# Will this change to a Trainium2 kernel pass its check?

The kernel runs 3 model parts in a row (ast, owsm, falcon3) on the 8 cores of one Trainium2 chip. It is written with Tile and Bass and kept as a source tree under src/, which a build step joins into one file. The check builds it, runs it in the instruction-level simulator with the race detector on, and compares the outputs with a reference. The source before the change passes.

## The change

~~~diff
--- a/src/ast/attend.py
+++ b/src/ast/attend.py
@@ -22,7 +22,9 @@
         out, mixed, root = sent(a)[part(h)[0], :, h // 2, :], mixed.rearrange("p (c t) -> p c t", c=8), root.rearrange("p (c t) -> p c t", c=8)
         done.append(s.dve.step(nc.vector.tensor_tensor(out, mixed, root, ALU.mult)))
         return done[-1]
-    Pipeline(s, tiles, part, finish).run({1: lambda: s.pe.wait(*project.values(s, l, relayed))})
+    values = project.Values(s, l, relayed)
+    values.part(0)
+    Pipeline(s, tiles, lambda t: t % 2 == 1, part, finish).run({1: lambda: values.part(1), 2: lambda: values.part(2), 3: values.ready})
     arrived, free = s.exchange.scatter(f"scatter_a{l}", got(a), sent(a), "R p s b t -> s p b (R t)", [done[-1]])
     s.free.give("send", free)
     return arrived
--- a/src/ast/config.py
+++ b/src/ast/config.py
@@ -1,8 +1,8 @@
 LAYERS, D, KT, FF = 2, 768, 6, 3072
 Q, HALF = 320, 40
 Q_TILES = ((0, 107), (107, 107), (214, 106))
-LOADS = [("a0up4", "a1qkv"), ("a1up5", "in3")]
+LOADS = [("a0down1", "a1up4"), ("in2", "out1")]
 EXCHANGES = ["gather_a0", "scatter_a0", "gather_a1", "scatter_a1", "y0"]
 TURN_BANKS, OUT_BANKS, BACK_BANKS, UP_BANKS, BIAS_BANK, WARM_BANK = (4, 5), (0, 1), (4, 5), (2, 3, 6, 7), 7, 6
-WARM_NORM, WARM_GATHER, WARM_SCATTER, WARM_FEED = 12, (8, 12), 8, 7
+WARM_NORM, WARM_GATHER, WARM_SCATTER, WARM_FEED = 10, (3, 2), 7, 6
 
--- a/src/ast/project.py
+++ b/src/ast/project.py
@@ -55,21 +55,26 @@
         src = a["hall"][:, 4 * i:4 * i + 4].rearrange("p c (k t) -> p k c t", k=KT)
         mark = s.pool.step(nc.gpsimd.tensor_copy(a["hallk"][:].rearrange("p k (c t) -> p k c t", c=C)[:, :, 4 * i:4 * i + 4], src))
     return mark
-def values(s, l, relayed):
-    nc, a, pe, w = s.nc, s.a, s.pe, s.stream.get(f"a{l}qkv")
-    pe.wait(relayed)
-    marks = []
-    for i, (b, n) in enumerate(((6, 2), (7, 2), (6, 1))):
+class Values:
+    def __init__(self, s, l, relayed):
+        self.s, self.l, self.relayed, self.marks = s, l, relayed, []
+    def part(self, i):
+        s, nc, a, pe = self.s, self.s.nc, self.s.a, self.s.pe
+        b, n, w = (6, 7, 6)[i], (2, 2, 1)[i], s.stream.get(f"a{self.l}qkv")
+        pe.wait(self.relayed)
         s.free.take(pe, of=[b])
         for j in range(n):
             t, out = 128 * (2 * i + j), a.bank(b, 384)[:, 192 * j:192 * j + 192]
             nc.tensor.matmul(out, a["ident"][:, 0:1].broadcast_to([128, 128]), a["vrow"][:], start=True, stop=False)
             for k in range(KT):
                 mm = nc.tensor.matmul(out, a["hallk"][:, k, t:t + 128], w[:, k, 384:576], start=False, stop=k == KT - 1)
+        used = pe.step(mm)
         line, copy = ((s.act, nc.scalar.copy), (s.dve, nc.vector.tensor_copy), (s.act, nc.scalar.copy))[i]
-        line.wait(pe.step(mm))
-        marks.append(line.step(copy(a["v"][:, 2 * i:2 * i + n, :].rearrange("p j c -> p (j c)"), a.bank(b, 192 * n))))
-        s.free.give(b, marks[-1])
-    s.stream.done(f"a{l}qkv", pe.last())
-    return marks
+        line.wait(used)
+        self.marks.append(line.step(copy(a["v"][:, 2 * i:2 * i + n, :].rearrange("p j c -> p (j c)"), a.bank(b, 192 * n))))
+        s.free.give(b, self.marks[-1])
+        if i == 2:
+            s.stream.done(f"a{self.l}qkv", used)
+    def ready(self):
+        self.s.pe.wait(*self.marks)
 
--- a/src/common/attention.py
+++ b/src/common/attention.py
@@ -5,7 +5,8 @@
     def __init__(self, q, k, v, nq, group, mix, root, ready, bias=None):
         self.q, self.k, self.v, self.nq, self.group, self.mix, self.root, self.ready, self.bias = q, k, v, nq, group, mix, root, ready, bias
 class Pipeline:
-    def __init__(self, s, tiles, part, finish):
+    def __init__(self, s, tiles, on_dve, part, finish):
+        self.on_dve, self.open = on_dve, []
         self.s, self.nc, self.tiles, self.part, self.finish = s, s.nc, tiles, part, finish
         self.top, self.exp, self.root, self.turned, self.copied, self.mixed = ([None] * len(tiles) for _ in range(6))
     def small(self, t, kind):
@@ -42,7 +43,7 @@
         self.turned[t] = s.pe.step(mm)
         s.dve.wait(self.exp[t])
         self.root[t] = s.dve.step(nc.vector.reciprocal(s.a["roots"][0:n, t:t + 1], self.small(t, 1)))
-        line = s.dve if t % 3 == 2 else s.act
+        line = s.dve if self.on_dve(t) else s.act
         line.wait(self.turned[t], *([self.mixed[t - 2]] if t >= 2 else []))
         copy = nc.scalar.copy if line is s.act else nc.vector.tensor_copy
         self.copied[t] = line.step(copy(s.a["probt"][:, t % 2, :, 0:n], out))
@@ -62,10 +63,8 @@
             mm = nc.tensor.matmul(s.a.bank(b, 512)[:, at:at + x.nq], x.v(j), s.a["probt"][:, t % 2, j, 0:x.nq], start=j == 0, stop=j == 4)
         self.mixed[t] = s.pe.step(mm)
         if t + 1 == len(self.tiles) or self.tiles[t + 1].group != x.group:
-            done = self.close(x, self.mixed[t], rooted if len(banks) == 2 else self.mixed[t])
-            for b in banks:
-                s.free.give(b, done)
-    def close(self, x, mixed, rooted):
+            self.open.append((x, self.mixed[t], rooted if len(banks) == 2 else self.mixed[t], banks))
+    def close(self, x, mixed, rooted, banks):
         s, g = self.s, x.group
         rows, n = self.part(g)
         b, at = x.root
@@ -74,17 +73,20 @@
         s.free.take(s.act, of=[("rootb", g % 2)])
         s.dve.wait(s.act.step(self.nc.scalar.copy(root, s.a.bank(b, 512)[rows, at + x.nq - n:at + x.nq])), mixed)
         done = self.finish(g, s.a.bank(x.mix[0], n)[rows], root)
-        s.free.give(("rootb", g % 2), done)
-        return done
+        for name in (("rootb", g % 2), *banks):
+            s.free.give(name, done)
     def run(self, hooks):
         n = len(self.tiles)
         for t in range(n + 3):
             if t < n:
                 self.scores(t)
+            while self.open:
+                self.close(*self.open.pop())
             if t in hooks:
                 hooks[t]()
             if 0 <= t - 2 < n:
                 self.turn(t - 2)
             if 0 <= t - 3 < n:
                 self.mix(t - 3)
+        self.close(*self.open.pop())
 
--- a/src/owsm/attend.py
+++ b/src/owsm/attend.py
@@ -18,7 +18,8 @@
     def finish(g, mixed, root):
         t = 1 + 128 * (g % 5)
         return s.dve.step(nc.vector.tensor_tensor(a["mixn"][part(g)[0], t:t + 128], mixed, root, ALU.mult))
-    Pipeline(s, tiles, part, finish).run({1: lambda: s.pe.wait(*project.values(s, relayed))} | hooks)
+    values = project.Values(s, relayed)
+    Pipeline(s, tiles, lambda t: t % 3 != 0, part, finish).run({0: lambda: values.part(0), 1: lambda: values.part(1), 3: values.ready} | hooks)
     m = a["mixn"][:]
     windows = bass.AP(tensor=m.tensor, offset=m.offset, ap=[list(m.ap[0]), [T, 8], [1, WIN]])
     recv = a["recv"][:].rearrange("p (r t) -> p r t", r=8)[:, :, 0:WIN]
--- a/src/owsm/config.py
+++ b/src/owsm/config.py
@@ -1,11 +1,11 @@
 D, KT, XT = 1024, 8, 6
 TAPS, MERGE_TAPS = 5, 3
 WIN, EDGE = 82, 3
-LOADS = ("oqkv", "merge1", "up1")
+LOADS = ("mdown2", "fdown3")
 EXCHANGES = ["gather_o", "edges", "scatter_o"]
 TURN_BANKS, UNIT_BANKS, GATE_BANKS, UNIT_TURN_BANKS, BIAS_BANK = (4, 5), (2, 3), (0, 1), (6, 7), 7
 CONV_BANKS, LOC_BANKS, ATT_BANKS, MERGE_BANKS = (0, 1), (2, 3), (4, 5), ((6, 7), (0, 1))
 FLIP_BANKS = (2, 3)
 SUM_BANKS, BACK_BANKS, UP_BANKS, WARM_BANK = (2, 3), (4, 5), (0, 1, 6, 7), 4
-WARM_NORM, WARM_MLP = 12, 7
+WARM_NORM, WARM_MLP = 9, 6
 
--- a/src/owsm/layer.py
+++ b/src/owsm/layer.py
@@ -1,9 +1,8 @@
 from src.owsm import attend, edges, local, merge, mlp, norm, output, project, unit
 from src.owsm.config import LOADS
 def attention(s, after, clean, y0):
-    s.stream.allow(LOADS[0], *after)
     got, hloc = norm.run(s, after)
-    s.stream.allow(LOADS[1], got)
+    s.stream.allow(LOADS[0], got)
     x_ready = norm.residual(s, after)
     folded, biases = project.prepare(s)
     cleared = project.clear(s)
@@ -17,7 +16,7 @@
     s.dve.wait(clean, s.toeplitz)
     extended = []
     arrived = attend.run(s, ready, relayed, {6: lambda: extended.append(edges.extend(s, edges_got))})
-    s.stream.allow(LOADS[2], arrived)
+    s.stream.allow(LOADS[1], arrived)
     y0.arrive()
     return arrived, extended[0], x_ready
 def branches(s, arrived, extended, x_ready, taps):
--- a/src/owsm/plan.py
+++ b/src/owsm/plan.py
@@ -9,7 +9,7 @@
     return [Piece(f"{name}{i}", [128, 4, 1024], [(ALL, src[:, i])]) for i in order]
 def pieces(ins):
     qkv = [((ALL, i), ins["owsm_w_" + n][:, :].rearrange("(k p) n -> p k n", p=128)) for i, n in enumerate("qkv")]
-    return (by_columns(ins, "in", "in", (2, 3, 0, 1)) + [Piece("oqkv", [128, 3, 8, 128], qkv)] + by_columns(ins, "out", "out", range(2))
+    return ([Piece("oqkv", [128, 3, 8, 128], qkv)] + by_columns(ins, "in", "in", (2, 3, 0, 1)) + by_columns(ins, "out", "out", range(2))
             + by_columns(ins, "oo", "o", range(2)) + by_rows(ins, "merge", "merge", (2, 3, 0, 1)) + by_columns(ins, "mup", "mup", range(4))
             + by_rows(ins, "mdown", "mdown", range(4)))
 def rows(ins):
--- a/src/owsm/project.py
+++ b/src/owsm/project.py
@@ -51,20 +51,25 @@
         src = a["hall"][:, 4 * i:4 * i + 4].rearrange("p c (k t) -> p k c t", k=XT)
         mark = s.pool.step(nc.gpsimd.tensor_copy(a["hallk"][:].rearrange("p k (c t) -> p k c t", c=C)[:, :, 4 * i:4 * i + 4], src))
     return mark
-def values(s, relayed):
-    nc, a, pe, w = s.nc, s.a, s.pe, s.stream.get("oqkv")
-    pe.wait(relayed)
-    marks = []
-    for b, j0, n in ((6, 0, 4), (7, 4, 1)):
+class Values:
+    def __init__(self, s, relayed):
+        self.s, self.relayed, self.marks = s, relayed, []
+    def part(self, i):
+        s, nc, a, pe = self.s, self.s.nc, self.s.a, self.s.pe
+        (b, j0, n), w = ((6, 0, 4), (7, 4, 1))[i], s.stream.get("oqkv")
+        pe.wait(self.relayed)
         s.free.take(pe, of=[b])
         for j in range(n):
             t, out = 128 * (j0 + j), a.bank(b, 512)[:, 128 * j:128 * j + 128]
             nc.tensor.matmul(out, a["ident"][:, 0:1].broadcast_to([128, 128]), a["vrow"][:, 0:128], start=True, stop=False)
             for k in range(XT):
                 mm = nc.tensor.matmul(out, a["hallk"][:, k, t:t + 128], w[:, V, k, :], start=False, stop=k == XT - 1)
-        s.act.wait(pe.step(mm))
-        marks.append(s.act.step(nc.scalar.copy(a["v"][:, j0:j0 + n, 0:128], a.bank(b, 128 * n).rearrange("p (j f) -> p j f", j=n))))
-        s.free.give(b, marks[-1])
-    s.stream.done("oqkv", pe.last())
-    return marks
+        used = pe.step(mm)
+        s.act.wait(used)
+        self.marks.append(s.act.step(nc.scalar.copy(a["v"][:, j0:j0 + n, 0:128], a.bank(b, 128 * n).rearrange("p (j f) -> p j f", j=n))))
+        s.free.give(b, self.marks[-1])
+        if i == 1:
+            s.stream.done("oqkv", used)
+    def ready(self):
+        self.s.pe.wait(*self.marks)
 
--- a/src/schedule.py
+++ b/src/schedule.py
@@ -72,7 +72,6 @@
             mark = owsm_layer.branches(s, *marks, made)
         with section(s, "hidden", [y1.done()]):
             got = falcon_norm.send(s, mark)
-            s.stream.allow("fdown3", got)
             y1.send([got])
             res = down.residual(s, y1.rows, y1.got)
             hid = hidden.run(s, falcon_norm.gain(s, got))
~~~

## Review

The change defers the attention close, splits the value projection into parts, and moves weight-load gates in LOADS and the piece oqkv in owsm/plan.py. First question: which files make up src/, so that the stream, free and engine-line code can be located?

~~~text
$ wc -l src/*
    1 src/NAME
   28 src/ast/attend.py
    7 src/ast/config.py
   43 src/ast/feed.py
   22 src/ast/ffn.py
   13 src/ast/layer.py
   36 src/ast/norm.py
   15 src/ast/output.py
   26 src/ast/plan.py
   74 src/ast/project.py
  206 src/build.py
   56 src/common/arena.py
   89 src/common/attention.py
   15 src/common/consts.py
   18 src/common/exchange.py
   34 src/common/fold.py
   14 src/common/hidden.py
    3 src/common/matmul.py
   40 src/common/norm.py
   38 src/common/order.py
   12 src/common/section.py
   31 src/common/setup.py
   25 src/common/softmax.py
   17 src/common/state.py
   40 src/common/stream.py
   47 src/common/tokens.py
   52 src/common/vectors.py
    7 src/common/warm.py
    3 src/falcon3/config.py
   41 src/falcon3/down.py
   22 src/falcon3/hidden.py
   39 src/falcon3/mlp.py
   37 src/falcon3/norm.py
   12 src/falcon3/plan.py
    9 src/main.py
   25 src/owsm/attend.py
   10 src/owsm/config.py
   32 src/owsm/edges.py
   35 src/owsm/ffn.py
   26 src/owsm/layer.py
   29 src/owsm/local.py
   40 src/owsm/merge.py
   43 src/owsm/mlp.py
   39 src/owsm/norm.py
   18 src/owsm/output.py
   30 src/owsm/plan.py
   21 src/owsm/positions.py
   69 src/owsm/project.py
   10 src/owsm/taps.py
   47 src/owsm/unit.py
   84 src/schedule.py
 1730 total
~~~

The listing shows 1730 lines in src/, with src/common/stream.py at 40 lines and src/common/attention.py at 89. How does stream.py place weight pieces into slots, and what do allow, get and done do in it?

~~~text
$ cat -n src/common/stream.py | sed -n '1,40p'
1	from src.common import arena
2	from src.common.order import Loads
3	LANES = 3
4	class Piece:
5	    def __init__(self, name, shape, parts):
6	        self.name, self.shape, self.parts = name, shape, parts
7	        self.bytes = arena.size(shape, arena.BF)
8	class Stream:
9	    def __init__(self, tc, sp, pe, touch, pieces):
10	        self.nc, self.sp, self.pe, self.touch, self.pieces = tc.nc, sp, pe, touch, pieces
11	        self.lanes = [Loads(tc, f"lane{i}") for i in range(LANES)]
12	        self.index = {p.name: i for i, p in enumerate(pieces)}
13	        self.next, self.limit, self.gates, self.used, self.tile, self.landed = 0, 0, {}, [], {}, {}
14	        at, live = arena.RING, []
15	        for i, p in enumerate(pieces):
16	            if at + p.bytes > arena.END:
17	                at = arena.RING
18	            p.at, at = at, at + p.bytes
19	            p.need = max((j + 1 for j, q in live if q.at < p.at + p.bytes and p.at < q.at + q.bytes), default=0)
20	            live = [(j, q) for j, q in live if j >= p.need] + [(i, p)]
21	    def allow(self, last, *marks):
22	        self.gates[self.limit] = marks
23	        self.limit = self.index[last] + 1
24	        self.run()
25	    def run(self):
26	        while self.next < self.limit and self.pieces[self.next].need <= len(self.used):
27	            p, lane = self.pieces[self.next], self.lanes[self.next % LANES]
28	            self.sp.wait(lane.all(), *self.gates.pop(self.next, ()), *self.used[p.need - 1:p.need] if p.need else ())
29	            t = self.tile[p.name] = self.touch(self.nc.alloc_sbuf_tensor_at("w_" + p.name, p.shape, arena.BF, offset=p.at))
30	            for where, src in p.parts:
31	                lane.start(self.nc.sync.dma_start(out=t[where], in_=src))
32	            self.landed[p.name] = lane.all()
33	            self.next += 1
34	    def get(self, name, *lines):
35	        for line in lines or (self.pe,):
36	            line.wait(self.landed[name])
37	        return self.touch(self.tile[name])
38	    def done(self, name, mark):
39	        self.used += [mark] * (self.index[name] + 1 - len(self.used))
40	        self.run()
~~~

The listing shows src/common/attention.py at 89 lines, holding the Pipeline that the change rewrites. Which waits and bank takes do scores, turn, mix and close hold before the change?

~~~text
$ cat -n src/common/attention.py | sed -n '1,80p'
1	from concourse import mybir
2	ALU, ACT, AX = mybir.AluOpType, mybir.ActivationFunctionType, mybir.AxisListType
3	SCORES, TURN, MIX = ((0, 1), (2, 3)), (4, 5), (6, 7)
4	class Tile:
5	    def __init__(self, q, k, v, nq, group, mix, root, ready, bias=None):
6	        self.q, self.k, self.v, self.nq, self.group, self.mix, self.root, self.ready, self.bias = q, k, v, nq, group, mix, root, ready, bias
7	class Pipeline:
8	    def __init__(self, s, tiles, part, finish):
9	        self.s, self.nc, self.tiles, self.part, self.finish = s, s.nc, tiles, part, finish
10	        self.top, self.exp, self.root, self.turned, self.copied, self.mixed = ([None] * len(tiles) for _ in range(6))
11	    def small(self, t, kind):
12	        n = self.tiles[t].nq
13	        return self.s.a["small"][0:n, 3 * t + kind:3 * t + kind + 1]
14	    def prob(self, t):
15	        return self.s.a["prob"][0:self.tiles[t].nq, t % 3]
16	    def scores(self, t):
17	        s, nc, x = self.s, self.nc, self.tiles[t]
18	        s.pe.wait(*x.ready)
19	        s.free.take(s.pe, of=SCORES[t % 2])
20	        out = s.a.bank(SCORES[t % 2][0], 320, 2)[0:x.nq]
21	        for i in range(2):
22	            mm = nc.tensor.matmul(out[:, i, :], x.q, x.k[:, 320 * i:320 * i + 320], start=True, stop=True)
23	        s.dve.wait(s.pe.step(mm), *([self.exp[t - 2]] if x.bias is not None and t >= 2 else []))
24	        if x.bias is None:
25	            src, sign = out, 1.0
26	            self.top[t] = s.dve.step(nc.vector.tensor_reduce(self.small(t, 0), out, AX.XY, ALU.max, negate=True))
27	        else:
28	            src, sign = s.a["biased"][0:x.nq, t % 2, :].rearrange("q (i r) -> q i r", i=2), -1.0
29	            bias = x.bias.rearrange("q (i r) -> q i r", i=2)
30	            self.top[t] = s.dve.step(nc.vector.tensor_tensor_reduce(src, out, bias, -1.0, 3.0e38, ALU.add, ALU.min, self.small(t, 0)))
31	        s.act.wait(self.top[t], *([self.turned[t - 3]] if t >= 3 else []))
32	        self.exp[t] = s.act.step(nc.scalar.activation(self.prob(t).rearrange("q (i r) -> q i r", i=2), src, ACT.Exp, bias=self.small(t, 0), scale=sign, accum_out=self.small(t, 1)))
33	        for b in SCORES[t % 2]:
34	            s.free.give(b, self.exp[t] if x.bias is None else self.top[t])
35	    def turn(self, t):
36	        s, nc, n, b = self.s, self.nc, self.tiles[t].nq, TURN[t % 2]
37	        s.pe.wait(self.exp[t])
38	        s.free.take(s.pe, of=[b])
39	        out = s.a.bank_bf(b, 640).rearrange("p (j q) -> p j q", j=5)[:, :, 0:n]
40	        for j in range(5):
41	            mm = nc.tensor.transpose(out[:, j, :], self.prob(t)[:, 128 * j:128 * j + 128], s.a["ident"][0:n, 0:n])
42	        self.turned[t] = s.pe.step(mm)
43	        s.dve.wait(self.exp[t])
44	        self.root[t] = s.dve.step(nc.vector.reciprocal(s.a["roots"][0:n, t:t + 1], self.small(t, 1)))
45	        line = s.dve if t % 3 == 2 else s.act
46	        line.wait(self.turned[t], *([self.mixed[t - 2]] if t >= 2 else []))
47	        copy = nc.scalar.copy if line is s.act else nc.vector.tensor_copy
48	        self.copied[t] = line.step(copy(s.a["probt"][:, t % 2, :, 0:n], out))
49	        s.free.give(b, self.copied[t])
50	    def mix(self, t):
51	        s, nc, x = self.s, self.nc, self.tiles[t]
52	        banks = sorted({x.mix[0], x.root[0]})
53	        if t == 0 or self.tiles[t - 1].group != x.group:
54	            s.free.take(s.pe, of=banks)
55	        s.pe.wait(self.root[t])
56	        b, at = x.root
57	        mm = nc.tensor.matmul(s.a.bank(b, 512)[:, at:at + x.nq], s.a["roots"][0:x.nq, t:t + 1].broadcast_to([x.nq, 128]), s.a["ident"][0:x.nq, 0:x.nq], start=True, stop=True)
58	        rooted = s.pe.step(mm)
59	        s.pe.wait(self.copied[t])
60	        b, at = x.mix
61	        for j in range(5):
62	            mm = nc.tensor.matmul(s.a.bank(b, 512)[:, at:at + x.nq], x.v(j), s.a["probt"][:, t % 2, j, 0:x.nq], start=j == 0, stop=j == 4)
63	        self.mixed[t] = s.pe.step(mm)
64	        if t + 1 == len(self.tiles) or self.tiles[t + 1].group != x.group:
65	            done = self.close(x, self.mixed[t], rooted if len(banks) == 2 else self.mixed[t])
66	            for b in banks:
67	                s.free.give(b, done)
68	    def close(self, x, mixed, rooted):
69	        s, g = self.s, x.group
70	        rows, n = self.part(g)
71	        b, at = x.root
72	        root = s.a["rootb"][rows, g % 2, 0:n]
73	        s.act.wait(rooted)
74	        s.free.take(s.act, of=[("rootb", g % 2)])
75	        s.dve.wait(s.act.step(self.nc.scalar.copy(root, s.a.bank(b, 512)[rows, at + x.nq - n:at + x.nq])), mixed)
76	        done = self.finish(g, s.a.bank(x.mix[0], n)[rows], root)
77	        s.free.give(("rootb", g % 2), done)
78	        return done
79	    def run(self, hooks):
80	        n = len(self.tiles)
~~~

The listing shows src/common/order.py at 38 lines, likely the home of step, wait, give and take. What do these do, and what happens on a take of a name that was given or never given?

~~~text
$ cat -n src/common/order.py | sed -n '1,38p'
1	class Line:
2	    def __init__(self, tc, eng, name):
3	        self.eng, self.sem, self.n, self.seen = eng, tc.alloc_semaphore(name), 0, {}
4	    def step(self, inst):
5	        inst.then_inc(self.sem, 1)
6	        self.n += 1
7	        return self, self.n
8	    def last(self):
9	        return self, self.n
10	    def wait(self, *marks):
11	        for by, n in marks:
12	            if n > self.seen.get(by, 0):
13	                self.eng.wait_ge(by.sem, n)
14	                self.seen[by] = n
15	class Loads:
16	    def __init__(self, tc, name):
17	        self.sem, self.n = tc.alloc_semaphore(name), 0
18	    def start(self, dma):
19	        dma.then_inc(self.sem, 16)
20	        self.n += 16
21	    def all(self):
22	        return self, self.n
23	class Arrival:
24	    def __init__(self, handle):
25	        self.handle, self.sem, self.n = handle, handle.sem, 0
26	    def add(self, n):
27	        self.n += n
28	        return self, self.n
29	class Credits:
30	    def __init__(self):
31	        self.users = {}
32	    def take(self, *lines, of):
33	        for name in of:
34	            marks = self.users.pop(name, ())
35	            for line in lines:
36	                line.wait(*marks)
37	    def give(self, name, *marks):
38	        self.users[name] = [*self.users.get(name, ()), *marks]
~~~

In order.py lines 32-38 a take pops what was given so far, so a take built before its give finds no mark and does not wait. In stream.py lines 14-20 pieces go round a ring from arena.RING to arena.END, and need guards only against older pieces. Gates hold only allow's marks. Which tensors lie where in arena.py, and can any tensor lie inside the ring?

~~~text
$ cat -n src/common/arena.py | sed -n '1,56p'
1	from concourse import mybir
2	BF, F32 = mybir.dt.bfloat16, mybir.dt.float32
3	BASE, END = 16512, 229344
4	P, T, C = 128, 80, 8
5	def size(shape, dtype):
6	    n = 1
7	    for d in shape[1:]:
8	        n *= d
9	    return -(-n * (2 if dtype == BF else 4) // 32) * 32
10	def plan(entries, at):
11	    out = {}
12	    for name, shape, dtype in entries:
13	        out[name] = (at, shape, dtype)
14	        at += size(shape, dtype)
15	    return out, at
16	FIXED, AT = plan([
17	    ("ident", [P, P], BF), ("flip", [P, P], BF), ("cols", [P, 384], F32), ("cols16", [P, 32], BF), ("rows", [P, 1024], BF), ("qrows", [P, 640], BF),
18	    ("stats", [P, 64], F32), ("small", [P, 64], F32), ("roots", [P, 16], BF), ("rootb", [P, 2, 320], BF), ("biases", [P, 16], F32), ("x", [P, 1024], F32), ("y_bf", [P, 1024], BF),
19	    ("xhat", [P, 1024], BF), ("xmine", [P, 8 * T], BF), ("hmine", [P, 8, T], BF), ("yt", [P, 8, T], BF), ("hall", [P, C, 6 * T], BF), ("send", [P, 672], BF),
20	    ("recv", [P, C * 84], BF), ("vrow", [P, 192], BF), ("hidt", [P, 24, T], BF), ("spare", [P, 640], BF),
21	], BASE)
22	ATTEND, ATTEND_END = plan([
23	    ("hallk", [P, 6, C * T], BF), ("qt", [P, 2, 640], BF), ("kt", [P, 2, 640], BF), ("v", [P, 5, 192], BF), ("prob", [P, 3, 640], BF), ("probt", [P, 2, 5, P], BF),
24	], AT)
25	OWSM, OWSM_END = plan([
26	    ("hloc", [P, 8, T], BF), ("aext", [P, 8, 82], BF), ("uext", [P, 8, 86], BF), ("edge", [P, 2, 40], BF), ("edges", [P, 10, 2, 40], BF),
27	    ("valid", [P, 96], BF), ("pick", [P, 2, 96], BF), ("gated", [P, 8, 82], BF), ("pair", [P, 16, 82], BF), ("merged", [P, 16, T], BF),
28	    ("taps", [P, 40, P], BF), ("mtaps", [P, 48, P], BF),
29	], ATTEND_END)
30	OVER = [
31	    plan([("raw", [P, 2, P], F32)], FIXED["hidt"][0]), plan([("u32", [P, 1024], F32)], FIXED["hidt"][0]), plan([("biased", [P, 2, 640], F32)], FIXED["hidt"][0]),
32	    plan([("mixn", [P, 672], BF)], FIXED["send"][0]), plan([("toeplitz", [P, 2, 1152], BF)], OWSM["pair"][0]), plan([("hankel", [P, 2, 1152], BF)], OWSM["mtaps"][0] + 7680),
33	    plan([("stage", [P, 3, P], BF)], OWSM["gated"][0]),
34	    plan([("fall", [P, C, 8 * T], BF), ("fh", [P, 16, 96], BF), ("fsilu", [P, 2, 384], F32), ("fhid", [P, 8, 96], BF)], ATTEND["hallk"][0]),
35	    plan([("fpart", [P, 2048], BF), ("fgot", [P, C, 256], BF), ("fres", [P, 256], BF), ("ffin", [P, 256], BF), ("fout", [P, C, 256], BF)], OWSM["taps"][0]),
36	]
37	RING = OWSM_END
38	PLAN = FIXED | ATTEND | OWSM
39	for over, _ in OVER:
40	    PLAN = PLAN | over
41	assert FIXED["hidt"][0] + size([P, 1280], F32) <= AT and OVER[-2][1] <= ATTEND_END and OVER[-1][1] <= OWSM_END
42	class Arena:
43	    def __init__(self, tc):
44	        self.nc = tc.nc
45	        self.slab = self.nc.alloc_sbuf_tensor("arena", [P, (END - self.nc.sbuf_base) // 2 - 64], BF)
46	        self.psum = self.nc.alloc_psum_tensor("banks", [P, 8, 512], F32)
47	        self.t = {name: self.nc.alloc_sbuf_tensor_at(name, shape, dtype, offset=at) for name, (at, shape, dtype) in PLAN.items()}
48	        self.touched = {}
49	    def __getitem__(self, name):
50	        return self.touch(self.t[name])
51	    def touch(self, tensor):
52	        return self.touched.setdefault(tensor.name, tensor)
53	    def bank(self, b, width, n=1):
54	        return self.psum[:, b:b + n, 0:width] if n > 1 else self.psum[:, b, 0:width]
55	    def bank_bf(self, b, width):
56	        return self.psum[:, b, 0:width // 2].bitcast(BF)
~~~

The arena lines put the ring after OWSM_END, so no tensor of PLAN lies in it. Which pieces, shapes and order does ast/plan.py give to the stream?

~~~text
$ cat -n src/ast/plan.py | sed -n '1,26p'
1	from src.ast.config import D, FF, KT, LAYERS
2	from src.common.stream import Piece
3	ALL = slice(None)
4	def pieces(ins):
5	    out = []
6	    for l in range(LAYERS):
7	        parts = [((ALL, ALL, slice(192 * i, 192 * i + 192)), ins["ast_w_" + n][l].rearrange("(k p) n -> p k n", p=128)) for i, n in enumerate("qkv")]
8	        out.append(Piece(f"a{l}qkv", [128, KT, 576], parts))
9	        wo = ins["ast_w_o"][l].rearrange("(g r) n -> r g n", g=4)
10	        out.append(Piece(f"a{l}oA", [128, 4, D], [(ALL, wo[0:128])]))
11	        out.append(Piece(f"a{l}oB", [128, 4, D], [(slice(64, 128), wo[128:192])]))
12	        up = ins["ast_w_up"][l].rearrange("(k p) n -> p k n", p=128)
13	        out += [Piece(f"a{l}up{i}", [128, KT, 512], [(ALL, up[:, :, 512 * i:512 * i + 512])]) for i in range(6)]
14	        down = ins["ast_w_down"][l].rearrange("(i k p) n -> p i k n", p=128, k=4)
15	        out += [Piece(f"a{l}down{i}", [128, 4, D], [(ALL, down[:, i])]) for i in range(6)]
16	    return out
17	def names(n):
18	    return [f"a{l}b_{n}" for l in range(LAYERS)]
19	def rows(ins):
20	    up = ins["ast_b_up"][:, :].rearrange("l (r f) -> (l r) f", f=1024)
21	    return [(0, names("up"), FF // 1024, up, 0), (6, names("o"), 1, ins["ast_b_o"][:, :], 0), (8, names("down"), 1, ins["ast_b_down"][:, :], 0)]
22	def projection_rows(ins):
23	    return [(0, names(n), 1, ins["ast_b_" + n][:, :], 192 * i) for i, n in enumerate("qkv")]
24	def columns(ins):
25	    return [([f"a{l}{n}" for l in range(LAYERS)], ins["ast_" + n][:, :].rearrange("l (k f) -> (l k) f", f=128)) for n in ("g_a", "b_a", "g_m", "b_m")]
26	BIAS16 = ("a0b_a", LAYERS * KT)
~~~

In attention.py lines 64-67 the mix banks were given back inside mix, where the new code gives them in close, called from run. Which pieces, shapes and order does owsm/plan.py add, before oqkv is moved to the front?

~~~text
$ cat -n src/owsm/plan.py | sed -n '1,30p'
1	from src.common.stream import Piece
2	from src.owsm.config import MERGE_TAPS, TAPS
3	ALL = slice(None)
4	def by_columns(ins, name, key, order):
5	    src = ins["owsm_w_" + key][:, :].rearrange("(k p) n -> p k n", p=128)
6	    return [Piece(f"{name}{i}", [128, 8, 512], [(ALL, src[:, :, 512 * i:512 * i + 512])]) for i in order]
7	def by_rows(ins, name, key, order):
8	    src = ins["owsm_w_" + key][:, :].rearrange("(i k p) n -> p i k n", p=128, k=4)
9	    return [Piece(f"{name}{i}", [128, 4, 1024], [(ALL, src[:, i])]) for i in order]
10	def pieces(ins):
11	    qkv = [((ALL, i), ins["owsm_w_" + n][:, :].rearrange("(k p) n -> p k n", p=128)) for i, n in enumerate("qkv")]
12	    return (by_columns(ins, "in", "in", (2, 3, 0, 1)) + [Piece("oqkv", [128, 3, 8, 128], qkv)] + by_columns(ins, "out", "out", range(2))
13	            + by_columns(ins, "oo", "o", range(2)) + by_rows(ins, "merge", "merge", (2, 3, 0, 1)) + by_columns(ins, "mup", "mup", range(4))
14	            + by_rows(ins, "mdown", "mdown", range(4)))
15	def rows(ins):
16	    out, r = [], 10
17	    for n in ("in", "mup", "o", "out", "merge", "mdown"):
18	        src = ins["owsm_b_" + n][:].rearrange("(r f) -> r f", f=1024)
19	        out.append((r, ["b_" + n], src.shape[0], src, 0))
20	        r += src.shape[0]
21	    return out
22	def projection_rows(ins):
23	    return [(2, ["b_" + n], 1, ins["owsm_b_" + n][:].rearrange("(r f) -> r f", r=1), 128 * i) for i, n in enumerate("qkv")]
24	def columns(ins):
25	    return [([n], ins["owsm_" + n][:].rearrange("(k f) -> k f", f=128)) for n in ("g_a", "b_a", "g_g", "b_g", "g_s", "b_s", "g_m", "b_m")]
26	BIAS16 = ("b_a", 8)
27	def taps(ins):
28	    return [([f"tap{j}" for j in range(TAPS)], ins["owsm_taps"][:, :].rearrange("j (k f) -> (j k) f", f=128))]
29	def merge_taps(ins):
30	    return [([f"mtap{j}" for j in range(MERGE_TAPS)], ins["owsm_merge_taps"][:, :].rearrange("j (k f) -> (j k) f", f=128))]
~~~

Stream line 39 marks each unfilled earlier piece used, so order of done matters once oqkv precedes in2. In owsm/layer.py, does unit use in2 before or after attend finishes oqkv?

~~~text
$ cat -n src/owsm/layer.py | sed -n '1,26p'
1	from src.owsm import attend, edges, local, merge, mlp, norm, output, project, unit
2	from src.owsm.config import LOADS
3	def attention(s, after, clean, y0):
4	    s.stream.allow(LOADS[0], *after)
5	    got, hloc = norm.run(s, after)
6	    s.stream.allow(LOADS[1], got)
7	    x_ready = norm.residual(s, after)
8	    folded, biases = project.prepare(s)
9	    cleared = project.clear(s)
10	    unit_marks, gate = unit.project(s, hloc)
11	    centred = unit.centre(s, unit_marks)
12	    ready = project.keys_and_queries(s, got, folded, biases, cleared)
13	    relayed = project.relay(s, got)
14	    own = unit.turn(s, centred)
15	    edges_got = edges.gather(s, [*own, gate], clean)
16	    y0.send(after)
17	    s.dve.wait(clean, s.toeplitz)
18	    extended = []
19	    arrived = attend.run(s, ready, relayed, {6: lambda: extended.append(edges.extend(s, edges_got))})
20	    s.stream.allow(LOADS[2], arrived)
21	    y0.arrive()
22	    return arrived, extended[0], x_ready
23	def branches(s, arrived, extended, x_ready, taps):
24	    loc = local.run(s, extended, taps)
25	    att = output.run(s, arrived)
26	    return mlp.run(s, merge.run(s, att, loc, x_ready))
~~~

The layer lines gave unit.project at line 10 before keys_and_queries at 12. Which functions in unit.py get and finish the in pieces, and which mark ends each piece?

~~~text
$ cat -n src/owsm/unit.py | sed -n '1,47p'
1	from concourse import mybir
2	from src.common import hidden, norm
3	from src.common.arena import T
4	from src.owsm.config import EDGE, GATE_BANKS, KT, UNIT_BANKS, UNIT_TURN_BANKS
5	ALU, ACT = mybir.AluOpType, mybir.ActivationFunctionType
6	def project(s, hloc):
7	    nc, a = s.nc, s.a
8	    s.pe.wait(*hloc)
9	    unit, gate = [], []
10	    for i, b in enumerate(UNIT_BANKS):
11	        w = s.stream.get(f"in{2 + i}")
12	        s.free.take(s.pe, of=[b])
13	        nc.tensor.matmul(a.bank(b, 512)[0:T], s.rows.pick("b_in", T, 1024), s.rows.row("b_in", 1024 + 512 * i, 512), start=True, stop=False)
14	        for k in range(KT):
15	            mm = nc.tensor.matmul(a.bank(b, 512)[0:T], a["hloc"][:, k, :], w[:, k, :], start=False, stop=k == KT - 1)
16	        mark = s.pe.step(mm)
17	        s.stream.done(f"in{2 + i}", mark)
18	        s.act.wait(mark)
19	        unit.append(s.act.step(nc.scalar.activation(a["u32"][0:T, 512 * i:512 * i + 512], a.bank(b, 512)[0:T], ACT.Gelu_apprx_tanh)))
20	        s.free.give(b, unit[-1])
21	    for i, b in enumerate(GATE_BANKS):
22	        w = s.stream.get(f"in{i}")
23	        hidden.open_bank(s, b, "b_in", 512 * i, 4, lambda lo: s.rows.pick("b_in", T, lo))
24	        mark = s.pe.step(hidden.add_tiles(s, b, 4, lambda k, m: w[:, k, 128 * m:128 * m + 128], [a["hloc"][:, k, :] for k in range(KT)]))
25	        s.stream.done(f"in{i}", mark)
26	        s.act.wait(mark)
27	        gate.append(s.act.step(nc.scalar.activation(a["aext"][:, 4 * i:4 * i + 4, 1:T + 1], a.bank(b, 320).rearrange("p (m t) -> p m t", m=4), ACT.Gelu_apprx_tanh)))
28	        s.free.give(b, gate[-1])
29	    s.table("natural_log_exp")
30	    return unit, gate[-1]
31	def centre(s, unit):
32	    u = s.a["u32"][0:T]
33	    root = norm.moments(s, [u[:, 0:512], u[:, 512:1024]], unit)
34	    return norm.centre(s, u, 1024, root)
35	def turn(s, marks):
36	    nc, a, done = s.nc, s.a, [None, None]
37	    for i, (ps, mark) in enumerate(norm.turn(s, UNIT_TURN_BANKS, KT, marks)):
38	        line = (s.dve, s.act)[i]
39	        line.wait(mark)
40	        for k in range(4):
41	            out, g, b = a["uext"][:, 4 * i + k, EDGE:EDGE + T], s.cols[1].col("g_s", 4 * i + k), s.cols[1].col("b_s", 4 * i + k)
42	            if i == 0:
43	                done[i] = s.dve.step(nc.vector.tensor_scalar(out, ps[:, k, :], g, b, ALU.mult, ALU.add))
44	            else:
45	                done[i] = s.act.step(nc.scalar.activation(out, ps[:, k, :], ACT.Identity, bias=b, scale=g))
46	        s.free.give(UNIT_TURN_BANKS[i], done[i])
47	    return done
~~~

On which engines is oqkv read in owsm/project.py, and which of those reads does the done mark of pe cover?

~~~text
$ cat -n src/owsm/project.py | sed -n '1,69p'
1	from concourse import mybir
2	from src.common import fold
3	from src.common.arena import C, T
4	from src.owsm.config import BIAS_BANK, KT, XT
5	ALU, ACT = mybir.AluOpType, mybir.ActivationFunctionType
6	Q, K, V = range(3)
7	def prepare(s):
8	    nc, v, w = s.nc, s.dve, s.stream.get("oqkv", s.pe, s.dve)
9	    norm_bias = [s.cols[1].col16("b_a", k) for k in range(KT)]
10	    _, biases = fold.bias_columns(s, BIAS_BANK, 0, [(f"b_{n}", 0, [w[:, i, k, :] for k in range(KT)], norm_bias) for i, n in enumerate("qk")], [])
11	    used, row = fold.value_row(s, BIAS_BANK, "b_v", [w[:, V, k, :] for k in range(KT)], norm_bias)
12	    s.pe.wait(row)
13	    by_tile = w[:].rearrange("p n k f -> p k n f")
14	    v.wait(fold.gains(s, by_tile, by_tile, [s.cols[1].col("g_a", k) for k in range(KT)], [used]))
15	    return v.step(nc.vector.tensor_tensor(by_tile[:, 0:KT - XT], by_tile[:, 0:KT - XT], by_tile[:, XT:KT], ALU.add)), biases
16	def clear(s):
17	    g = s.pool
18	    s.free.take(g, of=["send"])
19	    g.step(s.nc.gpsimd.memset(s.a["mixn"][:], 0.0))
20	    for h in range(2):
21	        g.wait(g.last())
22	        g.step(s.nc.gpsimd.memset(s.a["qt"][64 - 64 * h:128 - 64 * h, h, :], 0.0))
23	    g.wait(g.last())
24	    return g.last()
25	def keys_and_queries(s, got, folded, biases, cleared):
26	    nc, a, pe, w = s.nc, s.a, s.pe, s.stream.get("oqkv")
27	    hall = a["hall"][:].rearrange("p c (k t) -> p c k t", k=XT)
28	    pe.wait(folded, got)
29	    done = {}
30	    for n, banks in ((K, (0, 1)), (Q, (2, 3))):
31	        for i, b in enumerate(banks):
32	            s.free.take(pe, of=[b])
33	            for k in range(XT):
34	                mm = nc.tensor.matmul(a.bank(b, 320), w[:, n, k, :], hall[:, 4 * i:4 * i + 4, k, :], start=k == 0, stop=k == XT - 1)
35	        done[n] = pe.step(mm)
36	    s.act.wait(done[K], biases)
37	    out = a["kt"][:, 0, :].rearrange("p (i c) -> p i c", i=2)
38	    keys = s.act.step(nc.scalar.activation(out, a.bank(0, 320, 2), ACT.Identity, bias=a["biases"][:, K:K + 1]))
39	    s.dve.wait(done[Q], biases, cleared)
40	    for h in range(2):
41	        r = slice(64 * h, 64 * h + 64)
42	        out = a["qt"][r, h, :].rearrange("p (i c) -> p i c", i=2)
43	        queries = s.dve.step(nc.vector.tensor_scalar(out, a.bank(2, 320, 2)[r], a["biases"][r, Q:Q + 1], 0.125, ALU.add, ALU.mult))
44	    for b in range(4):
45	        s.free.give(b, keys if b < 2 else queries)
46	    return keys, queries
47	def relay(s, got):
48	    nc, a = s.nc, s.a
49	    s.pool.wait(got)
50	    for i in range(2):
51	        src = a["hall"][:, 4 * i:4 * i + 4].rearrange("p c (k t) -> p k c t", k=XT)
52	        mark = s.pool.step(nc.gpsimd.tensor_copy(a["hallk"][:].rearrange("p k (c t) -> p k c t", c=C)[:, :, 4 * i:4 * i + 4], src))
53	    return mark
54	def values(s, relayed):
55	    nc, a, pe, w = s.nc, s.a, s.pe, s.stream.get("oqkv")
56	    pe.wait(relayed)
57	    marks = []
58	    for b, j0, n in ((6, 0, 4), (7, 4, 1)):
59	        s.free.take(pe, of=[b])
60	        for j in range(n):
61	            t, out = 128 * (j0 + j), a.bank(b, 512)[:, 128 * j:128 * j + 128]
62	            nc.tensor.matmul(out, a["ident"][:, 0:1].broadcast_to([128, 128]), a["vrow"][:, 0:128], start=True, stop=False)
63	            for k in range(XT):
64	                mm = nc.tensor.matmul(out, a["hallk"][:, k, t:t + 128], w[:, V, k, :], start=False, stop=k == XT - 1)
65	        s.act.wait(pe.step(mm))
66	        marks.append(s.act.step(nc.scalar.copy(a["v"][:, j0:j0 + n, 0:128], a.bank(b, 128 * n).rearrange("p (j f) -> p j f", j=n))))
67	        s.free.give(b, marks[-1])
68	    s.stream.done("oqkv", pe.last())
69	    return marks
~~~

unit.py line 17 marks in2 done before project.py lines 26-34 read oqkv; the new order makes stream.py line 39 count oqkv as used then. Open hazards: mup1 over oqkv in the ring, bank 6 takes, rootb order. The oqkv tile is also rewritten by fold.gains, called at line 14 of owsm/project.py. Which engine writes the tile in fold.py?

~~~text
$ cat -n src/common/fold.py | sed -n '1,34p'
1	from concourse import mybir
2	ALU = mybir.AluOpType
3	def bias_columns(s, bank, at, columns, after):
4	    nc, pe, n = s.nc, s.pe, len(columns)
5	    pe.wait(*after)
6	    s.free.take(pe, of=[bank])
7	    ps = s.a.bank(bank, n)
8	    for i, (name, lo, tiles, norm_bias) in enumerate(columns):
9	        nc.tensor.matmul(ps[:, i:i + 1], s.qrows.row(name, lo, 128), s.qrows.pick(name, 1), start=True, stop=False)
10	        for k, w in enumerate(tiles):
11	            mm = nc.tensor.matmul(ps[:, i:i + 1], w, norm_bias[k], start=False, stop=k == len(tiles) - 1)
12	    used = pe.step(mm)
13	    s.dve.wait(used)
14	    done = s.dve.step(nc.vector.tensor_copy(s.a["biases"][:, at:at + n], ps))
15	    s.free.give(bank, done)
16	    return used, done
17	def value_row(s, bank, name, tiles, norm_bias):
18	    nc, pe, n = s.nc, s.pe, tiles[0].shape[-1]
19	    s.free.take(pe, of=[bank])
20	    ps = s.a.bank(bank, n)
21	    nc.tensor.matmul(ps, s.qrows.pick(name, 128), s.qrows.row(name, 0, n), start=True, stop=False)
22	    for k, w in enumerate(tiles):
23	        mm = nc.tensor.matmul(ps, norm_bias[k].broadcast_to([128, 128]), w, start=False, stop=k == len(tiles) - 1)
24	    used = pe.step(mm)
25	    s.dve.wait(used)
26	    done = s.dve.step(nc.vector.tensor_copy(s.a["vrow"][0:1, 0:n], ps[0:1]))
27	    s.free.give(bank, done)
28	    return used, done
29	def gains(s, out, w, columns, after):
30	    v = s.dve
31	    v.wait(*after)
32	    for k, c in enumerate(columns):
33	        mark = v.step(s.nc.vector.tensor_scalar(out[:, k], w[:, k], c, None, ALU.mult))
34	    return mark
~~~

Fold.py lines 30-33 show dve rewriting the tile. Does any other sp wait in src/ order mup1 after the oqkv reads?

~~~text
$ grep -rnE '\bsp\b|nc\.sync' src
src/schedule.py:35:            self.s.nc.sync.dma_start(out=out[:, c], in_=self.rows[:, c])
src/schedule.py:65:        s.stream = Stream(tc, s.sp, s.pe, a.touch, pieces)
src/schedule.py:82:            s.sp.wait(down.finish(s, down.run(s, hid), res))
src/schedule.py:84:        nc.sync.dma_start(out=outs[2][:, :], in_=a["fout"][0:96].rearrange("t r c -> t (r c)"))
src/common/stream.py:9:    def __init__(self, tc, sp, pe, touch, pieces):
src/common/stream.py:10:        self.nc, self.sp, self.pe, self.touch, self.pieces = tc.nc, sp, pe, touch, pieces
src/common/stream.py:28:            self.sp.wait(lane.all(), *self.gates.pop(self.next, ()), *self.used[p.need - 1:p.need] if p.need else ())
src/common/stream.py:31:                lane.start(self.nc.sync.dma_start(out=t[where], in_=src))
src/common/setup.py:11:    x.start(nc.sync.dma_start(out=a["y_bf"][0:T, 0:768], in_=ins["ast_x"][:, :]))
src/common/setup.py:19:    s.qrows = Rows(s, "qrows", s.sp, ast_plan.projection_rows(ins) + owsm_plan.projection_rows(ins), consts.fill(s, s.dve, "qrows"))
src/common/setup.py:20:    s.rows = Rows(s, "rows", s.sp, ast_plan.rows(ins) + owsm_plan.rows(ins), consts.fill(s, s.pool, "rows"))
src/common/setup.py:29:    for line in (s.pe, s.pool, s.sp):
src/common/state.py:8:        engines = {"pe": nc.tensor, "act": nc.scalar, "dve": nc.vector, "pool": nc.gpsimd, "sp": nc.sync}
src/common/state.py:9:        self.pe, self.act, self.dve, self.pool, self.sp = (Line(tc, e, n) for n, e in engines.items())
src/falcon3/down.py:27:    s.sp.wait(got)
src/falcon3/down.py:28:    loads.start(s.nc.sync.dma_start(out=s.a["fres"][0:N], in_=y1[FIRST:FIRST + N, bass.ds((s.core(s.sp) % 4) * 256, 256)]))
src/falcon3/mlp.py:39:    nc.sync.dma_start(out=s.outs[2][:, :], in_=a["fout"][0:N].rearrange("t r c -> t (r c)"))
~~~

The printed lines show no sp wait on the oqkv reads: stream.py line 28 takes lanes, gates and used marks. Mup1 over oqkv likely fires on these lines; the detector's timing rule stays open. Does the check report this as a data race?

## Verdict

1. owsm/plan.py puts oqkv before in2; the new gates allow pieces up to mdown2 after norm.run's got (layer.py lines 5-6).
2. Before, oqkv followed the in pieces, and its done came after the value reads (project.py line 68).
3. Now unit.project runs at layer.py line 10, and done("in2") fills used for each earlier piece that has none (stream.py line 39), so oqkv counts as used at in2's pe mark. The later done("oqkv") adds nothing.
4. Ring (121152 bytes): layer 0 takes 6912 + 14*6144 = 92928; a1qkv, oA, oB and up0 end at 118272; up1 wraps to 0, and eleven pieces of 6144 end at 67584. oqkv lies at 67584-73728; the in pieces and out0 end at 114688; out1 wraps, and eight pieces of 8192 end at 65536. mup1 lies at 65536-73728 and covers oqkv.
5. mup1's need is 31, met by in2's mark. Its DMA waits for that mark and its lane. Key and query reads (project.py line 34), value reads (line 64) and the dve gains on oqkv (fold.py line 33) are not ordered before it. This weighs most and likely fires: DMA writes race with these accesses.
6. Bank hazard: closes run before the next mix, so gives precede takes; value parts and mix write banks 6 and 7 on pe in order. Closed.
7. rootb: given in close before the slot's next take. Closed.
8. Open: the detector's timing rule; a stale read instead is less likely.

Forecast: data race.

## The check

~~~text
tile_stack_ast_owsm_falcon3.py: 44 modules, 1458 lines
E   concourse.bass_interp.WorkerRaceCondition: Worker process crashed during simulation: 1 (exit code 1), 2 (exit code 1), 3 (exit code 1), 4 (exit code 1), 5 (exit code 1), 6 (exit code 1), 7 (exit code 1), 8 (exit code 1)
E   Worker 1 raised bass_rust.RaceCondition: Single-core race (core 0)
E   WRITE(timed_kernel/w_mup1_2431) without proper synchronization with prior op READ(timed_kernel/w_oqkv_1316) which is PE instruction #1439, but this WRITE is only synchronized with PE instructions through #1339. The current op is SDMA packets on HWDGE queue of SP (qSPDynamicHW) engines 0,1,2,3,4,5,6,7,8,9,10,11,12,13,14,15 (#66 on engine 0).
E   Prior Instruction I-2576 :  PE Matmult out=[dt.float32@banks_set+1536:[[4096, 128], [1, 320]]] in=[dt.bfloat16@timed_kernel/hall_111_set+1920:[[3840, 128], [480, 4], [1, 80]], dt.bfloat16@timed_kernel/w_oqkv_1316_set:[[3072, 128], [1, 128]]] start_tensor_calc=True stop_tensor_calc=False tile_size=(128, 128) tile_position=(0, 0)  layer=timed_kernel
E   Current Instruction I-2432 :  SP DMACopy wait:S[pe]>=178 out=[dt.bfloat16@timed_kernel/w_mup1_2431_set:[[4096, 128], [512, 8], [1, 512]]] in=[dt.bfloat16@owsm_w_mup_set+512:[[2048, 128], [262144, 8], [1, 512]]] queue=qSPDynamicHW mode=Copy oob_is_err=True cce_op=AluOpType.bypass single_packet=False ant_dge_precooked=True  update:S[lane2]+=16 layer=timed_kernel
E   Prior READ AP: PhysicalAccessPattern(ap=[[3072, 128], [1, 128]], offset=0, dtype=dt.bfloat16, dynamic_ap_info=None, memref='timed_kernel/w_oqkv_1316', memsetref='timed_kernel/w_oqkv_1316_set', shape_register=None, bass_ap=None)
E   Current WRITE AP: PhysicalAccessPattern(ap=[[4096, 128], [512, 8], [1, 512]], offset=0, dtype=dt.bfloat16, dynamic_ap_info=None, memref='timed_kernel/w_mup1_2431', memsetref='timed_kernel/w_mup1_2431_set', shape_register=None, bass_ap=None)
E   Shadow view of prior READ:893
E   Shadow view of current WRITE:1613
E   Prior Instruction Traceback:
E     File "test_sim_stack_ast_owsm_falcon3.py", line 1161, in test_tile_stack_ast_owsm_falcon3
E       _rtest()
E     File "test_sim_stack_ast_owsm_falcon3.py", line 867, in test_tile_stack_ast_owsm_falcon3
E       _ret = tile_stack_ast_owsm_falcon3_kernel(tc, ins, outs)
E     File "src/main.py:9, in tile_stack_ast_owsm_falcon3_kernel
E       schedule__run(tc, ins, outs)
E     File "src/schedule.py:69, in schedule__run
E       marks = owsm_layer__attention(s, mark, clean, y0)
E     File "src/owsm/layer.py:11, in owsm_layer__attention
E       ready = owsm_project__keys_and_queries(s, got, folded, biases, cleared)
E     File "src/owsm/project.py:34, in owsm_project__keys_and_queries
E       mm = nc.tensor.matmul(a.bank(b, 320), w[:, n, k, :], hall[:, 4 * i:4 * i + 4, k, :], start=k == 0, stop=k == owsm_config__XT - 1)
E   Current Instruction Traceback:
E     File "test_sim_stack_ast_owsm_falcon3.py", line 1161, in test_tile_stack_ast_owsm_falcon3
E       _rtest()
E     File "test_sim_stack_ast_owsm_falcon3.py", line 867, in test_tile_stack_ast_owsm_falcon3
E       _ret = tile_stack_ast_owsm_falcon3_kernel(tc, ins, outs)
E     File "src/main.py:9, in tile_stack_ast_owsm_falcon3_kernel
E       schedule__run(tc, ins, outs)
E     File "src/schedule.py:69, in schedule__run
E       marks = owsm_layer__attention(s, mark, clean, y0)
E     File "src/owsm/layer.py:9, in owsm_layer__attention
E       unit_marks, gate = owsm_unit__project(s, hloc)
E     File "src/owsm/unit.py:17, in owsm_unit__project
E       s.stream.done(f"in{2 + i}", mark)
E     File "src/common/stream.py:40, in done
E       self.run()
E     File "src/common/stream.py:31, in run
E       lane.start(self.nc.sync.dma_start(out=t[where], in_=src))
E   caused by RuntimeError: in instruction I-2432: OpDebugInfo(OpDebugInfoData { op_name: None, tensorizer_id: None, filename: Some("tile_stack_ast_owsm_falcon3.py"), lineno: Some(180), bass_funcname: Some("common_stream__Stream.run"), kernel_name: Some("test_tile_stack_ast_owsm_falcon3:timed_kernel"), 
E   (The other workers' errors are in this exception's `raised`, and on stderr.)
1 failed
~~~

## Finding the cause

The run answered yes: the detector names w_mup1 written over w_oqkv while pe still reads it, with the DMA printed as waiting for pe 178. This patch keeps oqkv first and has the in pieces released by the last value read. Does the kernel pass, or does another fault appear?

The message names the SP DMA of w_mup1, issued from unit.py line 17 through stream.py line 31, as a write over w_oqkv that pe still reads at owsm/project.py line 34. The DMA waits for pe 178, and is ordered with pe only through instruction 1339, while the read is 1439. The change in owsm/plan.py put oqkv before in2, but unit.project still calls done("in2") before keys_and_queries and Values read oqkv. Stream.done, stream.py line 39, gives the mark to each unfilled earlier piece too, so oqkv got in2's mark, and its own later done added nothing. mup1 at ring bytes 65536-73728 covers oqkv at 67584-73728 and needs just 31 used pieces, so it was let go at once.

~~~diff
--- a/src/owsm/project.py
+++ b/src/owsm/project.py
@@ -69,7 +69,7 @@
         self.marks.append(s.act.step(nc.scalar.copy(a["v"][:, j0:j0 + n, 0:128], a.bank(b, 128 * n).rearrange("p (j f) -> p j f", j=n))))
         s.free.give(b, self.marks[-1])
         if i == 1:
-            s.stream.done("oqkv", used)
+            s.stream.done("in1", used)
     def ready(self):
         self.s.pe.wait(*self.marks)
 
--- a/src/owsm/unit.py
+++ b/src/owsm/unit.py
@@ -14,7 +14,6 @@
         for k in range(KT):
             mm = nc.tensor.matmul(a.bank(b, 512)[0:T], a["hloc"][:, k, :], w[:, k, :], start=False, stop=k == KT - 1)
         mark = s.pe.step(mm)
-        s.stream.done(f"in{2 + i}", mark)
         s.act.wait(mark)
         unit.append(s.act.step(nc.scalar.activation(a["u32"][0:T, 512 * i:512 * i + 512], a.bank(b, 512)[0:T], ACT.Gelu_apprx_tanh)))
         s.free.give(b, unit[-1])
@@ -22,7 +21,6 @@
         w = s.stream.get(f"in{i}")
         hidden.open_bank(s, b, "b_in", 512 * i, 4, lambda lo: s.rows.pick("b_in", T, lo))
         mark = s.pe.step(hidden.add_tiles(s, b, 4, lambda k, m: w[:, k, 128 * m:128 * m + 128], [a["hloc"][:, k, :] for k in range(KT)]))
-        s.stream.done(f"in{i}", mark)
         s.act.wait(mark)
         gate.append(s.act.step(nc.scalar.activation(a["aext"][:, 4 * i:4 * i + 4, 1:T + 1], a.bank(b, 320).rearrange("p (m t) -> p m t", m=4), ACT.Gelu_apprx_tanh)))
         s.free.give(b, gate[-1])
~~~

The kernel likely passes. Part 1 of Values now fills the marks of oqkv, in2, in3, in0 and in1 with its last pe mark, which follows the reads of these pieces in pe order, so mup1 waits for the value reads. The early load of oqkv stays; mup1 to mdown1 start somewhat later.

~~~text
tile_stack_ast_owsm_falcon3.py: 44 modules, 1456 lines
Relative error of output 0 in the simulator: 4.431e-03
Relative error of output 1 in the simulator: 5.514e-03
Relative error of output 2 in the simulator: 6.321e-03
1 passed
~~~

The fix was run again with one part left out at a time (lines of the changed kernel):
- src/owsm/project.py:72: not needed, the check passes without it.
- src/owsm/unit.py:17: needed; without it: E   concourse.bass_interp.WorkerRaceCondition: Worker process crashed during simulation: 1 (exit code 1), 2 (exit code 1), 3 (exit code 1), 4 (exit code 1), 5 (exit code 1), 6 (exit code 1), 7 (exit c
- src/owsm/unit.py:25: needed; without it: E   concourse.bass_interp.WorkerRaceCondition: Worker process crashed during simulation: 1 (exit code 1), 2 (exit code 1), 3 (exit code 1), 4 (exit code 1), 5 (exit code 1), 6 (exit code 1), 7 (exit c

What is left of the fix, which passes:

~~~diff
--- a/src/owsm/unit.py
+++ b/src/owsm/unit.py
@@ -14,7 +14,6 @@
         for k in range(KT):
             mm = nc.tensor.matmul(a.bank(b, 512)[0:T], a["hloc"][:, k, :], w[:, k, :], start=False, stop=k == KT - 1)
         mark = s.pe.step(mm)
-        s.stream.done(f"in{2 + i}", mark)
         s.act.wait(mark)
         unit.append(s.act.step(nc.scalar.activation(a["u32"][0:T, 512 * i:512 * i + 512], a.bank(b, 512)[0:T], ACT.Gelu_apprx_tanh)))
         s.free.give(b, unit[-1])
@@ -22,7 +21,6 @@
         w = s.stream.get(f"in{i}")
         hidden.open_bank(s, b, "b_in", 512 * i, 4, lambda lo: s.rows.pick("b_in", T, lo))
         mark = s.pe.step(hidden.add_tiles(s, b, 4, lambda k, m: w[:, k, 128 * m:128 * m + 128], [a["hloc"][:, k, :] for k in range(KT)]))
-        s.stream.done(f"in{i}", mark)
         s.act.wait(mark)
         gate.append(s.act.step(nc.scalar.activation(a["aext"][:, 4 * i:4 * i + 4, 1:T + 1], a.bank(b, 320).rearrange("p (m t) -> p m t", m=4), ACT.Gelu_apprx_tanh)))
         s.free.give(b, gate[-1])
~~~

## Why

In src/owsm/plan.py the change moved oqkv ahead of in2, while unit.project still called done("in2") before keys_and_queries. Stream.done fills the mark of each earlier piece that has none, so oqkv received in2's pe mark. In the ring mup1 overlaps oqkv and needs 31 used pieces, a count this call met. Its DMA on the SP queue waited for pe 178, and RaceCondition named w_mup1 written over w_oqkv, unordered with the read at src/owsm/project.py line 34. Without the done calls in src/owsm/unit.py the check passed; with either restored in the longer patch, WorkerRaceCondition returned, its tensors cut from the print.

For oqkv and the in pieces, the order that failed had a done fill the mark of a piece with reads still ahead; in the orders that passed, those reads came before the filling done.

Read before the verdict: src/common/stream.py:1-40, src/common/attention.py:1-80, src/common/order.py:1-38, src/common/arena.py:1-56, src/ast/plan.py:1-26, src/owsm/plan.py:1-30, src/owsm/layer.py:1-26, src/owsm/unit.py:1-47, src/owsm/project.py:1-69, src/common/fold.py:1-34.
